# Will this change to a Trainium2 kernel pass its check?

The kernel runs 3 model parts in a row (fastc, vitl, phimoe) on the 8 cores of one Trainium2 chip. It is written with Tile and Bass and kept as a source tree under src/, which a build step joins into one file. The check builds it, runs it in the instruction-level simulator with the race detector on, and compares the outputs with a reference. The source before the change passes.

## The change

~~~diff
--- a/src/common/memory.py
+++ b/src/common/memory.py
@@ -80,6 +80,7 @@
     "vl_c": (2048, "enter", "enter"),
     "vl_rinv": (209536, "enter", "vattend"),
     "vl_up2": (12288, "enter", "enter"),
+    "ph_gb_rows": (27648, "enter", "keys"),
     "vl_b_up": (12544, "enter", "mlp"),
     "vl_PT0": (2048, "vattend", "vattend"),
     "vl_PT1": (6144, "vattend", "vattend"),
@@ -88,6 +89,8 @@
     "vl_xr": (24576, "enter", "project"),
     "vl_b_down": (35840, "vattend", "project"),
     "ph_cols": (210752, "keys", "pattend"),
+    "ph_gb": (210784, "keys", "pattend"),
+    "ph_own_rows": (211904, "keys", "leave"),
     "ident32": (210944, "keys", "pattend"),
     "ph_mask": (211456, "keys", "pattend"),
     "ph_tiles16": (211520, "keys", "keys"),
@@ -113,6 +116,7 @@
     "ph_last_hid": (60928, "mlp", "mlp"),
     "ph_share": (12800, "mlp", "pattend"),
     "ph_shares": (22528, "mlp", "pattend"),
+    "ph_y1T": (12288, "pattend", "leave"),
     "vl_y10": (10240, "pattend", "leave"),
     "ph_xT": (15680, "pattend", "pattend"),
     "ph_c": (15936, "pattend", "pattend"),
@@ -122,7 +126,6 @@
     "ph_cn": (16768, "pattend", "pattend"),
     "ph_scaled": (17280, "pattend", "pattend"),
     "ph_hT": (18304, "pattend", "pattend"),
-    "ph_res": (18816, "pattend", "leave"),
     "ph_raw": (18944, "pattend", "pattend"),
     "ph_qk": (19104, "pattend", "pattend"),
     "ph_vT": (19264, "pattend", "pattend"),
--- a/src/phimoe/attend.py
+++ b/src/phimoe/attend.py
@@ -65,7 +65,7 @@
         made = mix(m, h, own, Pn, v_new)
         done.at(m.pe.now(), m.const.ident, h.shares, h.avg, h.ones, h.diag, h.xT, h.sq, h.hT, h.wq, h.wk, h.wv, h.rot, h.raw, h.qk, h.keys, h.sT, h.ident32,
                 h.Pn, h.vT, h.v_new, h.PT, h.PT_new, h.values, m.arena.pairs[3])
-        done.at(made, h.xT, h.c, h.sq, h.res, h.root, h.diag, h.ident32, h.cn, h.cols.cols, h.scaled, h.hT, h.raw, h.qk, h.sT, h.s_new, h.mask, h.stats,
+        done.at(made, h.xT, h.c, h.sq, h.y1T, h.root, h.diag, h.ident32, h.cn, h.gb, h.scaled, h.hT, h.raw, h.qk, h.sT, h.s_new, h.mask, h.stats,
                 h.P, h.Pn, h.PT, h.PT_new, h.mix, m.arena.pairs[3])
         done.act = [h.vT, h.v_new, h.P, h.s_new, h.stats, m.const.half, m.arena.pairs[3]]
         done.pool = [h.root, m.const.half]
--- a/src/phimoe/leave.py
+++ b/src/phimoe/leave.py
@@ -11,13 +11,13 @@
     nc, pe, act = m.nc, m.pe, m.act
     ps = m.arena.bank(6)[0:ROWS, 0:256]
     with section(m, "ph_leave") as done:
-        for j in range(2):
-            nc.tensor.matmul(ps[:, 128 * j : 128 * j + 128], lhsT=h.res[:, j, :], rhs=m.const.ident[:, :], start=j == 0, stop=False)
+        for k in range(8):
+            nc.tensor.matmul(ps[:, k:256:8], lhsT=h.y1T[:, k, :], rhs=h.own_rows[:, :], start=k == 0, stop=False)
         for k in range(16):
             t = nc.tensor.matmul(ps, lhsT=h.mixT[:, k, :], rhs=h.wo[:, k, :], start=False, stop=k == 15)
         act.wait(pe.did(t))
         act.did(nc.scalar.copy(out=h.y2[:, :], in_=ps))
-        done.pe = [h.res, h.mixT, h.wo, m.const.ident, m.arena.pairs[3]]
+        done.pe = [h.y1T, h.own_rows, h.mixT, h.wo, m.arena.pairs[3]]
         done.act = [h.y2, m.arena.pairs[3]]
 def mix_to_all(h):
     return to_all(h.mix_all[:, :, :], h.mix[:, :], "R p f -> S p R f")
--- a/src/phimoe/prepare.py
+++ b/src/phimoe/prepare.py
@@ -12,13 +12,19 @@
         dve.did(g.memset(h.ones[:, :], 1.0))
         for j in range(4):
             self.tiles = dve.did(g.tensor_copy(out=h.tiles16[:, j, :], in_=c.ident[0:OWN, 0:OWN]))
+        dve.did(g.tensor_copy(out=h.own_rows[:, :], in_=c.ident[:, m.ds((m.pid_dve & 3) * 32, 32)]))
+        ps = m.arena.bank16(4)[:, 64:96].rearrange("p (k r) -> p k r", r=4)
+        for k in range(8):
+            last = nc.tensor.transpose(ps[:, k, :], h.gb_rows[:, k:1024:8], c.ident[0:4, 0:4])
+        dve.wait(m.pe.did(last))
+        self.gb = dve.did(g.tensor_copy(out=h.gb[:, :, :], in_=ps))
         dve.wait(h.cols.turn(m, 5))
         dve.wait(dve.did(g.tensor_scalar(h.rot[:, :], c.ident[:, :], cos, None, ALU.mult)))
         dve.did(g.tensor_scalar(h.rot[0:64, 64:128], c.ident[0:64, 0:64], sin[0:64, :], None, ALU.mult))
         dve.did(g.tensor_scalar(h.rot[64:128, 0:64], c.minus[64:128, 64:128], sin[64:128, :], None, ALU.mult))
     def mask(self, m, h):
         nc, pe, dve, ps = m.nc, m.pe, m.dve, m.arena.bank(4)[0:64, 0:OWN]
-        pe.wait(self.tiles)
+        pe.wait(self.tiles, self.gb)
         dve.wait(pe.did(nc.tensor.matmul(ps, lhsT=h.tiles16[:, :, :].rearrange("b h c -> b (h c)"), rhs=m.const.ident[0:OWN, 0:OWN], start=True, stop=True)))
         dve.did(nc.vector.tensor_scalar(h.mask[:, :], ps, 1.0, 1e30, ALU.subtract, ALU.mult))
 def turn_keys(m, h, blocks):
@@ -36,7 +42,7 @@
 def prepare(m, h):
     with section(m, "ph_prepare") as done:
         Constants(m, h).mask(m, h)
-        done.pe = [h.cols.rows, h.tiles16, m.const.ident, m.arena.pairs[2]]
-        done.dve = [h.ones, h.cols.cols, h.mask, h.rot, h.tiles16, m.const.ident, m.const.minus, m.arena.pairs[2]]
+        done.pe = [h.cols.rows, h.gb_rows, h.tiles16, m.const.ident, m.arena.pairs[2]]
+        done.dve = [h.ones, h.gb, h.own_rows, h.cols.cols, h.mask, h.rot, h.tiles16, m.const.ident, m.const.minus, m.arena.pairs[2]]
         done.pool = [h.ident32, h.avg, h.root, m.const.ident]
 
--- a/src/phimoe/rows.py
+++ b/src/phimoe/rows.py
@@ -21,7 +21,7 @@
     by_row = lambda x: x.unsqueeze(1).to_broadcast(one)
     dve.wait(dve.did(nc.vector.tensor_tensor(h.c[:, :, :], h.xT[:, :, :], by_row(mean), ALU.subtract)))
     squares = dve.did(nc.vector.tensor_tensor(h.sq[:, :, :], h.c[:, :, :], h.c[:, :, :], ALU.mult))
-    dve.did(nc.vector.tensor_copy(out=h.res[:, :, :], in_=y1[:, m.ds((m.pid_dve & 3) * 2, 2), :]))
+    dve.did(nc.vector.tensor_copy(out=h.y1T[:, :, :], in_=y1))
     own.up(2)
     var = m.arena.bank(7)[0:OWN, 32:33]
     pe.wait(squares)
@@ -37,7 +37,7 @@
     pe.wait(diag)
     dve.wait(pe.did(nc.tensor.matmul(roots, lhsT=h.ones[:, :], rhs=h.diag[:, :], start=True, stop=True)))
     dve.wait(dve.did(nc.vector.tensor_tensor(h.cn[:, :, :], h.c[:, :, :], by_row(roots), ALU.mult)))
-    gain, bias = (h.cols.cols[:, 16 * j : 16 * j + 16].rearrange("p (c k) -> p c k", c=2).unsqueeze(3).to_broadcast(wide) for j in range(2))
+    gain, bias = (h.gb[:, :, 2 * j : 2 * j + 2].rearrange("p k c -> p c k").unsqueeze(3).to_broadcast(wide) for j in range(2))
     dve.wait(dve.did(nc.vector.tensor_tensor(h.scaled[:, :, :, :], h.cn[:, :, :].unsqueeze(1).to_broadcast(wide), gain, ALU.mult)))
     t = dve.did(nc.vector.tensor_tensor(h.hT[:, :, :, :], h.scaled[:, :, :, :], bias, ALU.add))
     own.down(42)
--- a/src/phimoe/state.py
+++ b/src/phimoe/state.py
@@ -7,7 +7,9 @@
 class Phimoe:
     def __init__(self, m, stream):
         at, i = m.arena.at, m.ins
-        self.cols = Columns(m, "ph", [(k, i["phimoe_" + k]) for k in ("g_a", "b_a")], spare=2)
+        self.cols = Columns(m, "ph", [], spare=2)
+        self.gb_rows, self.gb = at("ph_gb_rows", [4, 1024], BF16), at("ph_gb", [128, 8, 4], F32)
+        self.own_rows = at("ph_own_rows", [128, 32], BF16)
         self.ident32 = at("ident32", [128, 128], F32)
         self.mask = at("ph_mask", [64, OWN], F32)
         self.tiles16 = at("ph_tiles16", [OWN, 4, OWN], BF16)
@@ -30,7 +32,7 @@
         self.diag = at("ph_diag", [OWN, OWN], F32)
         self.ones = at("ph_ones", [OWN, 128], F32)
         self.cn = at("ph_cn", [128, 8, OWN], F32)
-        self.res = at("ph_res", [128, 2, ROWS], BF16)
+        self.y1T = at("ph_y1T", [128, 8, ROWS], BF16)
         self.scaled = at("ph_scaled", [128, 2, 8, OWN], F32)
         self.hT = at("ph_hT", [128, 2, 8, OWN], BF16)
         self.raw = at("ph_raw", [128, 5, OWN], BF16)
@@ -49,13 +51,20 @@
         self.mixT = at("ph_mixT", [128, 16, ROWS], BF16)
         self.y2 = at("ph_y2", [ROWS, 256], BF16)
         self.y2_all = at("ph_y2_all", [ROWS, 2048], BF16)
-        self.wq = stream.add_at("ph_wq", 16, RING_AT + 7 * SLOT, i["phimoe_w_q"])
-        self.wk, self.wv, self.wo = (stream.add_at("ph_w" + c, s, RING_AT + b, i["phimoe_w_" + c], "kv") for c, s, b in (("k", 17, 0), ("v", 17, 4096), ("o", 18, 8192)))
+        self.wq, self.wk, self.wv = (self.weight(m, stream, k, s, b, i["phimoe_w_" + k]) for k, s, b in (("q", 16, 7 * SLOT), ("k", 17, 0), ("v", 17, 4096)))
+        self.wo = stream.add_at("ph_wo", 18, RING_AT + 8192, i["phimoe_w_o"])
+    @staticmethod
+    def weight(m, stream, k, slot, inner, src):
+        t = m.arena.on("ph_w" + k, [128, 16, src.shape[1]], BF16, RING_AT + inner)
+        stream.load("ph_w" + k, slot, t, [(t[:, :, :].rearrange("p (c k) n -> p c (k n)", c=2), src.rearrange("(c p k) n -> p c (k n)", p=128, k=8))], "q" if k == "q" else "kv")
+        return t
     def load_small(self, batch, m):
         q, i, r = m.nc.sync, m.ins, self.cols.n - 2
         table = m.nc.inline_tensor(m.np.array([[r == 7] for r in range(8)], dtype="float32"), name="ph_last_core")
         batch.load(q, self.flag, (self.flag[:, :], table[m.ds(m.pid, 1), :].to_broadcast([128, 1])))
         self.cols.load(batch, q, [(self.cols.rows[r + j : r + j + 1, c : c + 64], i[k]) for j, k in enumerate(("phimoe_cos", "phimoe_sin")) for c in (0, 64)])
+    def load_late(self, batch, q, ins):
+        batch.load(q, self.gb_rows, *[(self.gb_rows[2 * j : 2 * j + 2, :], ins["phimoe_" + k].rearrange("(c n) -> c n", c=2)) for j, k in enumerate(("g_a", "b_a"))])
     def load(self, m, done):
         for t, k in ((self.keys, "phimoe_k_past"), (self.values, "phimoe_v_past")):
             batch = Batch(m, done, k)
--- a/src/schedule.py
+++ b/src/schedule.py
@@ -57,7 +57,7 @@
     with opened(m, outs, 2, "aside") as cc:
         cc.point_to_point(m, plan, outs)
     stream.start(7, 13, 14)
-    v.load_late(m)
+    v.load_late(m, h)
     with opened(m, [v.mix_got[:, :, :]], 1) as cc:
         vl_attend.attend(m, v)
         cc.send(vl_attend.to_owners(v))
--- a/src/vitl/last.py
+++ b/src/vitl/last.py
@@ -17,7 +17,7 @@
         done.at(pe.now(), h.last_got, v.up[0])
         x = m.arena.bank(7)[:, 0:256]
         for k in range(8):
-            last = nc.tensor.transpose(x[:, ROWS * k : ROWS * k + ROWS], v.xb[rows, 128 * k : 128 * k + 128], h.ident32[rows, rows])
+            last = nc.tensor.transpose(x[:, ROWS * k : ROWS * k + ROWS], v.xb[rows, k:1024:8], h.ident32[rows, rows])
         dve.wait(pe.did(last))
         kept = dve.did(nc.vector.tensor_scalar(h.last_x[:, :], x, h.flag[:, 0:1], None, ALU.mult))
         own.up(1)
@@ -25,7 +25,7 @@
         share = m.arena.bank(6)[:, 128:384]
         for k in range(8):
             for j in range(4):
-                last = nc.tensor.matmul(share[:, ROWS * k : ROWS * k + ROWS], lhsT=v.down[0][:, j, 128 * k : 128 * k + 128], rhs=h.last_hid[:, j, :], start=j == 0, stop=j == 3)
+                last = nc.tensor.matmul(share[:, ROWS * k : ROWS * k + ROWS], lhsT=v.down[0][:, j, k:1024:8], rhs=h.last_hid[:, j, :], start=j == 0, stop=j == 3)
         dve.wait(pe.did(last), kept)
         made = dve.did(nc.vector.scalar_tensor_tensor(h.share[:, :], share, 1 / SLOPE, h.last_x[:, :], ALU.mult, ALU.add))
         done.at(pe.now(), v.xb, h.ident32, v.down[0], h.last_hid, m.arena.pairs[3])
--- a/src/vitl/state.py
+++ b/src/vitl/state.py
@@ -53,11 +53,12 @@
         rows = lambda k, h: ins[f"vitl_{k}_a"][512 * h : 512 * h + 512].rearrange("(p k) -> p k", k=4)
         batch.load(q, self.gb16, *[(self.gb16[:, j, 4 * h : 4 * h + 4], rows(k, h)) for j, k in enumerate("gb") for h in range(2)])
         batch.load(q, self.bv, (self.bv[:, :], ins["vitl_b_v"].unsqueeze(0)))
-    def load_late(self, m):
+    def load_late(self, m, h):
         q, i = m.nc.sync, m.ins
         with section(m, "vl_load_late") as done:
             batch = Batch(m, done, "late")
             batch.load(q, self.b_o, (self.b_o[0:1, :], i["vitl_b_o"].unsqueeze(0)))
             batch.load(q, self.b_down, (self.b_down[:, :], i["vitl_b_down"].unsqueeze(0).to_broadcast([128, 1024])))
+            h.load_late(batch, q, i)
             batch.end()
 
~~~

## Review

The diff adds ph_gb_rows at 27648, ph_gb at 210784, ph_own_rows at 211904 and ph_y1T at 12288, and removes ph_res. The table in src/common/memory.py decides what shares those bytes. Which entries of the table lie beside the four new ones, over which phases, and what does the table's header say about its two phase names?

~~~text
$ cat -n src/common/memory.py | sed -n '1,80p'
1	STAGES = ("start", "ffn1", "heads", "attend", "conv", "ffn2", "out",
2	          "enter", "vattend", "keys", "project", "mlp",
3	          "pattend", "leave")
4	SLAB = 212_000
5	RING_AT, SLOT, RING = 61_440, 16_384, 8
6	FIXED_AT = RING_AT + RING * SLOT
7	PLAN = {
8	    "ident": (0, "start", "leave"),
9	    "minus": (256, "start", "keys"),
10	    "pick": (512, "start", "project"),
11	    "half": (1856, "start", "pattend"),
12	    "fc_early_rows": (2048, "start", "ffn1"),
13	    "fc_up_rows_f1": (6144, "start", "ffn1"),
14	    "fc_up_rows_f2": (7168, "start", "ffn1"),
15	    "fc_taps_rows": (3072, "start", "heads"),
16	    "fc_rows": (2432, "start", "heads"),
17	    "fc_bias_rows": (4096, "start", "ffn2"),
18	    "fc_angles": (9216, "start", "ffn1"),
19	    "fc_mix_got": (16000, "start", "conv"),
20	    "fc_n_stats": (18048, "start", "out"),
21	    "fc_n_mv": (18112, "start", "out"),
22	    "fc_n_rstd": (18144, "start", "out"),
23	    "fc_n_xn0": (18176, "start", "out"),
24	    "fc_n_xn1": (19200, "start", "out"),
25	    "fc_mask": (32704, "start", "conv"),
26	    "fc_xin0": (32768, "start", "ffn1"),
27	    "fc_xin1": (33792, "start", "ffn1"),
28	    "fc_rinv": (60896, "start", "attend"),
29	    "tops": (210976, "start", "vattend"),
30	    "fc_early_cols": (2304, "ffn1", "ffn1"),
31	    "fc_b_ups_f1": (2880, "ffn1", "ffn1"),
32	    "fc_b_ups_f2": (2944, "ffn1", "ffn2"),
33	    "fc_cols": (2688, "ffn1", "ffn2"),
34	    "fc_taps_cols": (3328, "ffn1", "heads"),
35	    "fc_trig": (8192, "ffn1", "ffn1"),
36	    "fc_x": (9856, "ffn1", "out"),
37	    "fc_hT": (20224, "ffn1", "ffn2"),
38	    "fc_diag": (21568, "ffn1", "conv"),
39	    "fc_trigT": (30784, "ffn1", "heads"),
40	    "fc_rot": (31424, "ffn1", "heads"),
41	    "fc_hid": (34816, "ffn1", "ffn1", "ffn2", "ffn2"),
42	    "fc_wqk": (40960, "ffn1", "heads"),
43	    "fc_qT": (53760, "ffn1", "attend"),
44	    "fc_kT": (56352, "ffn1", "attend"),
45	    "fc_V": (58912, "ffn1", "attend"),
46	    "fc_raw": (13952, "heads", "heads"),
47	    "fc_straight": (35328, "heads", "heads"),
48	    "fc_turned": (36608, "heads", "heads"),
49	    "fc_qk": (49152, "heads", "attend"),
50	    "fc_v0": (51712, "heads", "attend"),
51	    "fc_v1": (52736, "heads", "attend"),
52	    "fc_mix_send": (13952, "attend", "conv"),
53	    "fc_PT0": (32768, "attend", "attend"),
54	    "fc_PT1": (36224, "attend", "attend"),
55	    "fc_rest": (60256, "attend", "attend"),
56	    "fc_part": (60768, "attend", "attend"),
57	    "fc_bc_g_out": (6144, "conv", "out"),
58	    "fc_bc_b_out": (7168, "conv", "out"),
59	    "fc_gate": (32768, "conv", "conv"),
60	    "fc_u": (35456, "conv", "conv"),
61	    "vl_c_all0": (51200, "conv", "enter"),
62	    "vl_c_all1": (56320, "conv", "enter"),
63	    "vl_rows": (208896, "conv", "ffn2"),
64	    "vl_bv": (209984, "conv", "out"),
65	    "vl_gb16": (209408, "conv", "out"),
66	    "ph_rows": (210496, "conv", "keys"),
67	    "ph_flag": (209440, "conv", "mlp"),
68	    "vl_V": (13952, "ffn2", "vattend"),
69	    "vl_b_o": (25600, "ffn2", "project"),
70	    "fc_y00": (40960, "ffn2", "vattend"),
71	    "vl_qT": (43008, "ffn2", "vattend"),
72	    "vl_kT": (47104, "ffn2", "vattend"),
73	    "vl_cols": (209152, "ffn2", "project"),
74	    "vl_gain": (209920, "ffn2", "ffn2"),
75	    "vl_bv2": (210240, "ffn2", "enter"),
76	    "fc_cT0": (16064, "out", "enter"),
77	    "fc_cT1": (16704, "out", "enter"),
78	    "fc_y01": (41984, "out", "vattend"),
79	    "vl_bias": (209952, "out", "enter"),
80	    "vl_c": (2048, "enter", "enter"),
~~~

Lines 1-80 gave half of the answer: SLAB is 212000, keys lies after vattend and before project, ph_rows starts at 210496, tops at 210976 ends with vattend. The header does not explain the phase pairs. Which later entries lie around 210784, 211904, 27648 and 12288, and does the code below check overlaps of bytes and phases?

~~~text
$ cat -n src/common/memory.py | sed -n '80,159p'
80	    "vl_c": (2048, "enter", "enter"),
81	    "vl_rinv": (209536, "enter", "vattend"),
82	    "vl_up2": (12288, "enter", "enter"),
83	    "vl_b_up": (12544, "enter", "mlp"),
84	    "vl_PT0": (2048, "vattend", "vattend"),
85	    "vl_PT1": (6144, "vattend", "vattend"),
86	    "vl_mix_send": (18432, "vattend", "project"),
87	    "vl_mix_got": (20480, "vattend", "mlp"),
88	    "vl_xr": (24576, "enter", "project"),
89	    "vl_b_down": (35840, "vattend", "project"),
90	    "ph_cols": (210752, "keys", "pattend"),
91	    "ident32": (210944, "keys", "pattend"),
92	    "ph_mask": (211456, "keys", "pattend"),
93	    "ph_tiles16": (211520, "keys", "keys"),
94	    "ph_rot": (211648, "keys", "pattend"),
95	    "ph_avg": (14912, "keys", "pattend"),
96	    "ph_ones": (15168, "keys", "pattend"),
97	    "vl_mixT": (22528, "project", "project"),
98	    "vl_xb": (31744, "project", "leave"),
99	    "vl_n_stats": (37888, "project", "project"),
100	    "vl_n_mv": (27648, "project", "project"),
101	    "vl_n_rstd": (27680, "project", "project"),
102	    "vl_shift": (27712, "project", "project"),
103	    "vl_n_xn0": (38016, "project", "project"),
104	    "vl_hT": (40096, "project", "pattend"),
105	    "ph_last_send": (59392, "project", "mlp"),
106	    "vl_down3": (43008, "keys", "leave"),
107	    "ph_last_got": (28672, "project", "mlp"),
108	    "vl_hid0": (2048, "mlp", "leave"),
109	    "vl_hid1": (4096, "mlp", "leave"),
110	    "vl_hid2": (6144, "mlp", "leave"),
111	    "vl_hid3": (8192, "mlp", "leave"),
112	    "ph_last_x": (59904, "mlp", "mlp"),
113	    "ph_last_hid": (60928, "mlp", "mlp"),
114	    "ph_share": (12800, "mlp", "pattend"),
115	    "ph_shares": (22528, "mlp", "pattend"),
116	    "vl_y10": (10240, "pattend", "leave"),
117	    "ph_xT": (15680, "pattend", "pattend"),
118	    "ph_c": (15936, "pattend", "pattend"),
119	    "ph_sq": (16448, "pattend", "pattend"),
120	    "ph_diag": (16704, "pattend", "pattend"),
121	    "ph_root": (13312, "keys", "pattend"),
122	    "ph_cn": (16768, "pattend", "pattend"),
123	    "ph_scaled": (17280, "pattend", "pattend"),
124	    "ph_hT": (18304, "pattend", "pattend"),
125	    "ph_res": (18816, "pattend", "leave"),
126	    "ph_raw": (18944, "pattend", "pattend"),
127	    "ph_qk": (19104, "pattend", "pattend"),
128	    "ph_vT": (19264, "pattend", "pattend"),
129	    "ph_v_new": (19296, "pattend", "pattend"),
130	    "ph_sT": (19552, "pattend", "pattend"),
131	    "ph_s_new": (20064, "pattend", "pattend"),
132	    "ph_P": (20128, "pattend", "pattend"),
133	    "ph_Pn": (21216, "pattend", "pattend"),
134	    "ph_PT": (21760, "pattend", "pattend"),
135	    "ph_PT_new": (22016, "pattend", "pattend"),
136	    "ph_stats": (22144, "pattend", "pattend"),
137	    "ph_mix": (22176, "pattend", "leave"),
138	    "ph_mix_all": (26624, "pattend", "leave"),
139	    "vl_y11": (10752, "pattend", "leave"),
140	    "vl_y12": (11264, "leave", "leave"),
141	    "vl_y13": (11776, "leave", "leave"),
142	    "vl_y14": (12032, "leave", "leave"),
143	    "ph_mixT": (13376, "leave", "leave"),
144	    "ph_y2": (14400, "leave", "leave"),
145	    "ph_y2_all": (27648, "leave", "leave"),
146	}
147	def verify(sizes):
148	    index = STAGES.index
149	    spans = [(name, at, at + sizes[name], index(held[i]), index(held[i + 1])) for name, (at, *held) in PLAN.items() for i in range(0, len(held), 2)]
150	    for i, (name, lo, hi, first, last) in enumerate(spans):
151	        assert hi <= RING_AT or lo >= FIXED_AT + SLOT and hi <= SLAB, name
152	        for other, lo2, hi2, first2, last2 in spans[i + 1 :]:
153	            apart = hi <= lo2 or hi2 <= lo or last < first2 or last2 < first
154	            assert apart, f"{name} and {other} want the same bytes at the same time"
~~~

Lines 80-154 answered: verify asserts that any two entries lie apart in bytes or in stages, so an overlap in both stops the build. Candidate hazards: vl_y14 from 12032 against ph_y1T at 12288, ph_gb_rows against ph_last_got at 28672, the y1 layout change missed somewhere, an unwaited load. The diff uses y1 in src/phimoe/rows.py; where does y1 come from, and do any other readers depend on feature order?

~~~text
$ cat -n src/phimoe/rows.py | sed -n '1,60p'
1	from src.common.exchange import to_all
2	from src.common.names import ALU
3	from src.phimoe.config import EPS, OWN, ROWS
4	def shares_to_all(h):
5	    return to_all(h.shares[:, :, :], h.share[:, :], "R p f -> S p R f")
6	def rows(m, h, own):
7	    nc, pe, dve, pool = m.nc, m.pe, m.dve, m.pool
8	    half, wide, one = m.pid_dve & 1, [128, 2, 8, OWN], [128, 8, OWN]
9	    y1 = m.arena.bank(6)[:, 0:256]
10	    for r in range(8):
11	        last = nc.tensor.matmul(y1, lhsT=m.const.ident[:, :], rhs=h.shares[:, r, :], start=r == 0, stop=r == 7)
12	    y1 = y1.rearrange("p (k t) -> p k t", t=ROWS)
13	    dve.wait(pe.did(last))
14	    t = dve.did(nc.vector.tensor_copy(out=h.xT[:, :, :], in_=y1[:, :, m.ds(half * OWN, OWN)]))
15	    own.up(1)
16	    mean = m.arena.bank(7)[:, 0:OWN]
17	    pe.wait(t)
18	    for k in range(8):
19	        last = nc.tensor.matmul(mean, lhsT=h.avg[:, :], rhs=h.xT[:, k, :], start=k == 0, stop=k == 7)
20	    dve.wait(pe.did(last))
21	    by_row = lambda x: x.unsqueeze(1).to_broadcast(one)
22	    dve.wait(dve.did(nc.vector.tensor_tensor(h.c[:, :, :], h.xT[:, :, :], by_row(mean), ALU.subtract)))
23	    squares = dve.did(nc.vector.tensor_tensor(h.sq[:, :, :], h.c[:, :, :], h.c[:, :, :], ALU.mult))
24	    dve.did(nc.vector.tensor_copy(out=h.res[:, :, :], in_=y1[:, m.ds((m.pid_dve & 3) * 2, 2), :]))
25	    own.up(2)
26	    var = m.arena.bank(7)[0:OWN, 32:33]
27	    pe.wait(squares)
28	    for k in range(8):
29	        last = nc.tensor.matmul(var, lhsT=h.sq[:, k, :], rhs=h.avg[:, 0:1], start=k == 0, stop=k == 7)
30	    dve.wait(pe.did(last))
31	    pool.wait(dve.did(nc.vector.tensor_scalar(h.root[0:OWN, 0:1], var, EPS, None, ALU.add)))
32	    dve.wait(pool.did(nc.gpsimd.tensor_tensor(h.root[:, 1:2], h.root[:, 0:1], m.const.half[:, 0:1], ALU.pow)))
33	    diag = dve.did(nc.vector.tensor_scalar(h.diag[:, :], h.ident32[0:OWN, 0:OWN], h.root[0:OWN, 1:2], None, ALU.mult))
34	    own.up(1)
35	    own.down(6)
36	    roots = m.arena.bank(7)[:, 64 : 64 + OWN]
37	    pe.wait(diag)
38	    dve.wait(pe.did(nc.tensor.matmul(roots, lhsT=h.ones[:, :], rhs=h.diag[:, :], start=True, stop=True)))
39	    dve.wait(dve.did(nc.vector.tensor_tensor(h.cn[:, :, :], h.c[:, :, :], by_row(roots), ALU.mult)))
40	    gain, bias = (h.cols.cols[:, 16 * j : 16 * j + 16].rearrange("p (c k) -> p c k", c=2).unsqueeze(3).to_broadcast(wide) for j in range(2))
41	    dve.wait(dve.did(nc.vector.tensor_tensor(h.scaled[:, :, :, :], h.cn[:, :, :].unsqueeze(1).to_broadcast(wide), gain, ALU.mult)))
42	    t = dve.did(nc.vector.tensor_tensor(h.hT[:, :, :, :], h.scaled[:, :, :, :], bias, ALU.add))
43	    own.down(42)
44	    return t
~~~

Lines 6-44 of src/phimoe/rows.py answered: y1 sums h.shares, whose slices carry whatever feature order src/vitl/last.py gives; xT and cn carry that order on, mean and var do not depend on it, and gain and bias follow it. The diff's new transposes lie in src/phimoe/prepare.py. Which engine is g, and what stands before the transposes and reads cos and sin?

~~~text
$ cat -n src/phimoe/prepare.py | sed -n '1,60p'
1	from src.common.engines import section
2	from src.common.names import ALU
3	from src.phimoe.config import OWN
4	class Constants:
5	    def __init__(self, m, h):
6	        nc, dve, pool, c = m.nc, m.dve, m.pool, m.const
7	        g, r = nc.vector, h.cols.n - 2
8	        cos, sin = h.cols.cols[:, r : r + 1], h.cols.cols[:, r + 1 : r + 2]
9	        pool.did(nc.gpsimd.tensor_copy(out=h.ident32[:, :], in_=c.ident[:, :]))
10	        for t, value in ((h.avg, 1 / 1024), (h.root, 1.0)):
11	            pool.did(nc.gpsimd.memset(t[:, :], value))
12	        dve.did(g.memset(h.ones[:, :], 1.0))
13	        for j in range(4):
14	            self.tiles = dve.did(g.tensor_copy(out=h.tiles16[:, j, :], in_=c.ident[0:OWN, 0:OWN]))
15	        dve.wait(h.cols.turn(m, 5))
16	        dve.wait(dve.did(g.tensor_scalar(h.rot[:, :], c.ident[:, :], cos, None, ALU.mult)))
17	        dve.did(g.tensor_scalar(h.rot[0:64, 64:128], c.ident[0:64, 0:64], sin[0:64, :], None, ALU.mult))
18	        dve.did(g.tensor_scalar(h.rot[64:128, 0:64], c.minus[64:128, 64:128], sin[64:128, :], None, ALU.mult))
19	    def mask(self, m, h):
20	        nc, pe, dve, ps = m.nc, m.pe, m.dve, m.arena.bank(4)[0:64, 0:OWN]
21	        pe.wait(self.tiles)
22	        dve.wait(pe.did(nc.tensor.matmul(ps, lhsT=h.tiles16[:, :, :].rearrange("b h c -> b (h c)"), rhs=m.const.ident[0:OWN, 0:OWN], start=True, stop=True)))
23	        dve.did(nc.vector.tensor_scalar(h.mask[:, :], ps, 1.0, 1e30, ALU.subtract, ALU.mult))
24	def turn_keys(m, h, blocks):
25	    nc, pe, act = m.nc, m.pe, m.act
26	    with section(m, "ph_keys") as done:
27	        for j in blocks:
28	            b = j % 2
29	            ps = m.arena.bank16(b)
30	            for n in range(8):
31	                t = nc.tensor.transpose(ps[:, n * 128 : n * 128 + 128], h.keys[:, 4 * j + n // 2, n % 2, :], m.const.ident[:, :])
32	            act.wait(pe.did(t))
33	            t = act.did(nc.scalar.copy(out=h.keys[:, 4 * j : 4 * j + 4, :, :].rearrange("p b t k -> p (b t k)"), in_=ps))
34	            done.at(t, h.keys, m.arena.pairs[0])
35	        done.pe = [h.keys, m.const.ident, m.arena.pairs[0]]
36	def prepare(m, h):
37	    with section(m, "ph_prepare") as done:
38	        Constants(m, h).mask(m, h)
39	        done.pe = [h.cols.rows, h.tiles16, m.const.ident, m.arena.pairs[2]]
40	        done.dve = [h.ones, h.cols.cols, h.mask, h.rot, h.tiles16, m.const.ident, m.const.minus, m.arena.pairs[2]]
41	        done.pool = [h.ident32, h.avg, h.root, m.const.ident]
~~~

The lines answered: g is nc.vector, cos and sin come from columns r and r + 1, and the new transposes would stand ahead of h.cols.turn; in these lines nothing waits on PE for the gb_rows load. The diff changes y1's order through the slices of v.xb and v.down[0] from which last_x and share are made. Where are last_x, last_hid, share, xb, v.b_down and y14 made, placed and read?

~~~text
$ grep -rnE 'last_hid|last_x|last_got|last_send|\.shares?\b|b_down|vl_y1|load_late|\.y1\b|def section|class Batch|class Columns|class Stream|def add_at|def load\(' src
src/vitl/last.py:13:                last = nc.tensor.matmul(ps[j], lhsT=v.up[0][:, k, 128 * j : 128 * j + 128], rhs=h.last_got[:, k, :], start=k == 0, stop=k == 7)
src/vitl/last.py:16:            hid = act.did(nc.scalar.activation(out=h.last_hid[:, j, :], in_=ps[j], func=ACT.Silu, scale=SLOPE, bias=v.b_up[:, j : j + 1]))
src/vitl/last.py:17:        done.at(pe.now(), h.last_got, v.up[0])
src/vitl/last.py:22:        kept = dve.did(nc.vector.tensor_scalar(h.last_x[:, :], x, h.flag[:, 0:1], None, ALU.mult))
src/vitl/last.py:28:                last = nc.tensor.matmul(share[:, ROWS * k : ROWS * k + ROWS], lhsT=v.down[0][:, j, 128 * k : 128 * k + 128], rhs=h.last_hid[:, j, :], start=j == 0, stop=j == 3)
src/vitl/last.py:30:        made = dve.did(nc.vector.scalar_tensor_tensor(h.share[:, :], share, 1 / SLOPE, h.last_x[:, :], ALU.mult, ALU.add))
src/vitl/last.py:31:        done.at(pe.now(), v.xb, h.ident32, v.down[0], h.last_hid, m.arena.pairs[3])
src/vitl/last.py:32:        done.at(hid, h.last_hid, v.b_up, m.arena.pairs[3])
src/vitl/last.py:33:        done.at(made, h.last_x, h.flag, h.share, m.arena.pairs[3])
src/vitl/mlp.py:43:                y1 = v.y1[self.piece]
src/vitl/project.py:47:        sent = dve.did(nc.vector.tensor_copy(out=h.last_send[:, :, :], in_=v.hT[:, :, LAST : LAST + ROWS]))
src/vitl/project.py:48:        done.at(sent, h.last_send)
src/vitl/project.py:50:            dve.did(nc.vector.tensor_tensor(v.xb[:, cols], ps, v.b_down[:, cols], ALU.add))
src/vitl/project.py:53:        done.dve = [v.mixT, v.cols.cols, v.xb, v.b_down, v.shift, *s.own(), *s.xn, *m.arena.pairs[1:3]]
src/vitl/project.py:56:    cc.from_core(m, 7, h.last_got[:, :, :], h.last_send[:, :, :])
src/vitl/state.py:30:        self.b_down = at("vl_b_down", [128, 1024], BF16)
src/vitl/state.py:36:        self.y1 = [at(f"vl_y1{i}", [128, width], BF16) for i, (_, width, _) in enumerate(PIECES)]
src/vitl/state.py:51:    def load(self, batch, q, ins):
src/vitl/state.py:56:    def load_late(self, m):
src/vitl/state.py:58:        with section(m, "vl_load_late") as done:
src/vitl/state.py:61:            batch.load(q, self.b_down, (self.b_down[:, :], i["vitl_b_down"].unsqueeze(0).to_broadcast([128, 1024])))
src/schedule.py:60:    v.load_late(m)
src/schedule.py:69:    with opened(m, [h.last_got[:, :, :]], 1, "last") as cc:
src/schedule.py:72:    with opened(m, [h.shares[:, :, :]], 1) as cc:
src/schedule.py:75:    stream.start(16, 17, 18, behind=(h.shares,))
src/schedule.py:82:        store(out=rows[:, 0, cols], in_=v.y1[i][:, :])
src/schedule.py:84:    y1 = [(h.y1_all[i][:, :, :], v.y1[i][:, :]) for i in range(len(PIECES))]
src/common/engines.py:26:def section(m, name):
src/common/stream.py:7:class Batch:
src/common/stream.py:10:    def load(self, queue, tensor, *moves):
src/common/stream.py:17:class Stream:
src/common/stream.py:26:    def add_at(self, name, slot, offset, src, group=None):
src/common/stream.py:30:    def load(self, name, slot, tensor, moves, group=None):
src/common/columns.py:2:class Columns:
src/common/columns.py:13:    def load(self, batch, queue, more=()):
src/common/memory.py:89:    "vl_b_down": (35840, "vattend", "project"),
src/common/memory.py:105:    "ph_last_send": (59392, "project", "mlp"),
src/common/memory.py:107:    "ph_last_got": (28672, "project", "mlp"),
src/common/memory.py:112:    "ph_last_x": (59904, "mlp", "mlp"),
src/common/memory.py:113:    "ph_last_hid": (60928, "mlp", "mlp"),
(56 lines in all)
~~~

The grep answered in part: b_down enters xb at project.py:50, last_x and last_hid meet in last.py, y1 widths come from PIECES at vitl/state.py:36; last_got's writer is a message from core 7. The diff edits src/schedule.py:60. In what order do load_late, prepare, last_got's opening, the leave code and stream starts come, and which h is in scope at line 60?

~~~text
$ cat -n src/schedule.py | sed -n '28,107p'
28	    with opened(m, [f.qT[0:64, :], f.kT[0:64, :]], 2) as cc:
29	        queries_keys(m, f)
30	        cc.send(*to_heads(f))
31	    with opened(m, [f.V[:, :, 0:64]], 3, "values") as cc:
32	        values(m, f)
33	        cc.send(*values_to_heads(f))
34	    other_diagonals(m, f)
35	    stream.start(3, 4, 5, 6, behind=(f.kT, f.V))
36	    with opened(m, [f.mix_got[0:84, :, :]], 1) as cc:
37	        fc_attend.attend(m, f)
38	        cc.send(fc_attend.to_owners(f))
39	    stream.start(8, 9, behind=(f.mix_got,))
40	    load_small(m, f, v, h)
41	    with opened(m, [c[:, :, :, :] for c in v.c_all], 2) as cc:
42	        conv(m, f)
43	        stream.start(10, 11)
44	        ffn(m, f, f.x, "f2", f.f2up, f.f2down, Fold(m, v), then_out(m, f), 5)
45	        turn_out(m, f, 0)
46	        cc.send(to_next(f, v, 0))
47	        second_group(m, f)
48	        fold_bias_now(m, v)
49	        turn_keys(m, h, (0, 1))
50	        turn_out(m, f, 1)
51	        cc.send(to_next(f, v, 1))
52	def vitl(m, f, v, h, stream, y0_all):
53	    turn_bias(m, v)
54	    enter(m, v)
55	    stream.start(12, behind=v.c_all)
56	    plan, outs = rows_plan(f, v, y0_all)
57	    with opened(m, outs, 2, "aside") as cc:
58	        cc.point_to_point(m, plan, outs)
59	    stream.start(7, 13, 14)
60	    v.load_late(m)
61	    with opened(m, [v.mix_got[:, :, :]], 1) as cc:
62	        vl_attend.attend(m, v)
63	        cc.send(vl_attend.to_owners(v))
64	    store_rows(m, f, y0_all)
65	    prepare(m, h)
66	    turn_keys(m, h, (2, 3))
67	    stream.start(15, behind=(v.mix_got,))
68	    own = Own(m, v)
69	    with opened(m, [h.last_got[:, :, :]], 1, "last") as cc:
70	        project(m, v, h)
71	        last_to_all(m, h, cc)
72	    with opened(m, [h.shares[:, :, :]], 1) as cc:
73	        last_mlp(m, v, h, own)
74	        cc.send(shares_to_all(h))
75	    stream.start(16, 17, 18, behind=(h.shares,))
76	    return own
77	def phimoe(m, v, h, own):
78	    store = m.nc.sync.dma_start
79	    rows = m.outs[1][:, :].rearrange("(r p) f -> p r f", p=128)
80	    def y1_out(i):
81	        cols = slice(PIECES[i][0], PIECES[i][0] + PIECES[i][1])
82	        store(out=rows[:, 0, cols], in_=v.y1[i][:, :])
83	        store(out=rows[:, 1:8, cols], in_=h.y1_all[i][:, 1:8, :])
84	    y1 = [(h.y1_all[i][:, :, :], v.y1[i][:, :]) for i in range(len(PIECES))]
85	    with opened(m, [out for out, _ in y1[:2]], 2, "aside") as cc:
86	        ph_attend.attend(m, h, own)
87	        cc.gather(m, *y1[:2])
88	    with opened(m, [h.mix_all[:, :, :]], 1) as cc:
89	        cc.send(mix_to_all(h))
90	    with opened(m, [*(out for out, _ in y1[2:]), h.y2_all[:, :]], len(PIECES) - 1, "aside") as cc:
91	        rest(m, v, own, 32 - own.k)
92	        cc.gather(m, y1[2])
93	        collect(m, h)
94	        rest(m, v, own, 64)
95	        leave(m, h)
96	        cc.gather(m, *y1[3:], (y2_of_all(h), h.y2[:, :]))
97	    for _ in on_core_0(m, SP):
98	        for i in range(len(PIECES)):
99	            y1_out(i)
100	        store(out=m.outs[2][:, 0:256], in_=h.y2[:, :])
101	        store(out=m.outs[2][:, 256:2048], in_=h.y2_all[:, 256:2048])
102	def run(m):
103	    y0_all = m.nc.dram_tensor("y0_all", [1280, 512], BF16)
104	    stream = Stream(m)
105	    f, v, h = Fastc(m, stream), Vitl(m, stream), Phimoe(m, stream)
106	    m.arena.check()
107	    with in_written_order(m):
~~~

The schedule answered: in vitl h is the Phimoe argument, load_late runs at line 60, prepare at 65, last_got opens at 69, and leave follows rest in phimoe. The new load must be waited by PE, and q, k and v weights now go through Stream.load. In src/common/stream.py, how does Batch signal its end, and do add_at and load differ in layout or counting?

~~~text
$ cat -n src/common/stream.py | sed -n '1,70p'
1	from src.common.engines import section, whole
2	from src.common.memory import RING, RING_AT, SLOT
3	from src.common.names import BF16
4	def hold(m, tensors):
5	    if tensors:
6	        m.nc.sync.keepalive_nop([m.nc.sync.lower_ap(whole(t)) for t in tensors])
7	class Batch:
8	    def __init__(self, m, done, name):
9	        self.done, self.sem, self.count, self.tensors = done, m.tc.alloc_semaphore("in_" + name), 0, []
10	    def load(self, queue, tensor, *moves):
11	        for out, src in moves:
12	            queue.dma_start(out=out, in_=src).then_inc(self.sem, 16)
13	        self.count += 16 * len(moves)
14	        self.tensors.append(tensor)
15	    def end(self):
16	        self.done.more[(self.sem, self.count)] = self.tensors
17	class Stream:
18	    def __init__(self, m):
19	        self.m, self.loads, self.sems = m, {}, {}
20	    def add(self, name, slot, inner, src, group=None):
21	        t = self.place(name, slot, inner, src.shape[0] // 128, src.shape[1])
22	        self.load(name, slot, t, [(t[:, :, :], src.rearrange("(k p) n -> p k n", p=128))], group)
23	        return t
24	    def place(self, name, slot, inner, k, n):
25	        return self.m.arena.on(name, [128, k, n], BF16, RING_AT + (slot % RING) * SLOT + inner)
26	    def add_at(self, name, slot, offset, src, group=None):
27	        t = self.m.arena.on(name, [128, src.shape[0] // 128, src.shape[1]], BF16, offset)
28	        self.load(name, slot, t, [(t[:, :, :], src.rearrange("(k p) n -> p k n", p=128))], group)
29	        return t
30	    def load(self, name, slot, tensor, moves, group=None):
31	        self.loads.setdefault(slot, []).append((group or name, tensor, moves))
32	    def start(self, *slots, behind=()):
33	        with section(self.m, "load") as done:
34	            hold(self.m, behind)
35	            self.emit(done, *slots)
36	            next(iter(done.more.values())).extend(behind)
37	    def emit(self, done, *slots, first=None):
38	        for s in slots:
39	            groups = {}
40	            for group, tensor, moves in self.loads.pop(s):
41	                groups.setdefault(group, []).append((tensor, moves))
42	            for n, (group, loads) in enumerate(groups.items()):
43	                if first is not None and n >= first:
44	                    self.loads.setdefault(s, []).extend((group, *load) for load in loads)
45	                    continue
46	                sem, count = self.sem(s, group), 0
47	                for tensor, moves in loads:
48	                    for out, src in moves:
49	                        self.m.nc.sync.dma_start(out=out, in_=src).then_inc(sem, 16)
50	                        count += 16
51	                done.more[(sem, count)] = [tensor for tensor, _ in loads]
52	    def sem(self, slot, group):
53	        place, groups = slot % RING, self.sems.setdefault(slot % RING, {})
54	        names = groups.setdefault(slot, [])
55	        if group not in names:
56	            names.append(group)
57	        n = names.index(group)
58	        if (place, n) not in self.sems:
59	            self.sems[place, n] = self.m.tc.alloc_semaphore(f"in_{place}_{n}")
60	        return self.sems[place, n]
~~~

stream.py answered: Batch.end records (sem, count) with the tensors in done.more, 16 per move; add_at places a tensor and then calls load itself, load files the moves it is given, and emit counts 16 per DMA for both (lines 26-31, 46-51). The grep named section in src/common/engines.py. What does section do with done.more and done.pe?

~~~text
$ cat -n src/common/engines.py | sed -n '1,75p'
1	from contextlib import contextmanager
2	class Line:
3	    def __init__(self, sem, engine):
4	        self.engine, self.sem, self.n, self.seen = engine, sem, 0, {}
5	    def did(self, ins):
6	        ins.then_inc(self.sem, 1)
7	        self.n += 1
8	        return self, self.n
9	    def wait(self, *ticks):
10	        for tick in ticks:
11	            if tick is None:
12	                continue
13	            line, n = tick
14	            if self.seen.get(line, 0) < n:
15	                self.engine.wait_ge(line.sem, n)
16	                self.seen[line] = n
17	    def now(self):
18	        return self, self.n
19	class Done:
20	    def __init__(self):
21	        self.pe, self.act, self.dve, self.pool, self.more = [], [], [], [], {}
22	    def at(self, tick, *tensors):
23	        line, n = tick
24	        self.more.setdefault((line.sem, n), []).extend(tensors)
25	@contextmanager
26	def section(m, name):
27	    lines = {"pe": m.pe, "act": m.act, "dve": m.dve, "pool": m.pool}
28	    for line in lines.values():
29	        line.n, line.seen = 0, {}
30	    done, table = Done(), {}
31	    with m.tc.tile_critical(name=name, done=table):
32	        yield done
33	        for key, line in lines.items():
34	            tensors = getattr(done, key)
35	            assert line.n > 0 or not tensors, (name, key)
36	            if line.n:
37	                table.setdefault((line.sem, line.n), []).extend(whole(t) for t in tensors)
38	        for key, tensors in done.more.items():
39	            table.setdefault(key, []).extend(whole(t) for t in tensors)
40	def whole(t):
41	    return t[(slice(None),) * len(t.shape)]
42	class Banks:
43	    def __init__(self, m, banks):
44	        self.m, self.banks, self.turn, self.free = m, banks, 0, {}
45	    def take(self):
46	        b = self.banks[self.turn % len(self.banks)]
47	        self.turn += 1
48	        self.m.pe.wait(self.free.get(b))
49	        return b
50	    def give(self, b, tick):
51	        self.free[b] = tick
~~~

engines.py answered in part: section hands the table of (sem, count) to tile_critical at line 31 and fills it at lines 37 and 39; how Tile turns it into waits is not in these lines. New hazard: ph_y1T starts at 12288, inside pattend, and vl_b_up lies at 12544 until mlp in the table, while rows.py calls own.up in pattend. The schedule's Own leads to src/vitl/mlp.py: does up read v.b_up?

~~~text
$ cat -n src/vitl/mlp.py | sed -n '1,66p'
1	from src.common.engines import Banks, section
2	from src.common.names import ACT, ALU
3	from src.common.norms import in_turn
4	from src.vitl.config import PIECES, SLOPE
5	class Own:
6	    def __init__(self, m, v):
7	        self.m, self.v, self.t, self.piece, self.k = m, v, 0, 0, 0
8	    def begin(self, done):
9	        self.done, self.banks, self.made, self.used = done, Banks(self.m, (0, 1, 2, 3)), {}, {}
10	    def end(self):
11	        for tick, tensor in self.used.values():
12	            self.done.at(tick, tensor)
13	    def use(self, tick, *tensors):
14	        for t in tensors:
15	            self.used[tick[0], id(t)] = tick, t
16	    def up(self, n):
17	        m, v, nc = self.m, self.v, self.m.nc
18	        for t in range(self.t, self.t + n):
19	            b, w = self.banks.take(), v.up[t // 8]
20	            ps = m.arena.bank(b)[:, 0:128]
21	            for i, k in enumerate(in_turn(8)):
22	                last = nc.tensor.matmul(ps, lhsT=w[:, k, t % 8 * 128 : t % 8 * 128 + 128], rhs=v.hT[:, k, :], start=i == 0, stop=i == 7)
23	            ready = m.pe.did(last)
24	            m.act.wait(ready)
25	            self.made[t] = m.act.did(nc.scalar.activation(out=v.hid[t // 8][:, t % 8, :], in_=ps, func=ACT.Silu, scale=SLOPE, bias=v.b_up[:, t : t + 1]))
26	            self.banks.give(b, self.made[t])
27	            self.use(ready, w, v.hT, m.arena.pairs[b // 2])
28	            self.use(self.made[t], v.hid[t // 8], v.b_up, m.arena.pairs[b // 2])
29	        self.t += n
30	    def down(self, n):
31	        m, v, nc = self.m, self.v, self.m.nc
32	        for i in range(n):
33	            (first, width, b), k = PIECES[self.piece], self.k
34	            ps, pair = m.arena.bank(b)[:, 0:width], m.arena.pairs[b // 2]
35	            m.pe.wait(self.made.get(k), None if k else self.banks.free.get(b))
36	            last = nc.tensor.matmul(ps, lhsT=v.hid[k // 8][:, k % 8, :], rhs=v.down[k // 8][:, k % 8, first : first + width], start=k == 0, stop=k == 31)
37	            self.k = (k + 1) % 32
38	            if k % 8 == 7 or i == n - 1:
39	                ready = m.pe.did(last)
40	                self.use(ready, v.hid[k // 8], v.down[k // 8], pair)
41	            if k == 31:
42	                m.dve.wait(ready)
43	                y1 = v.y1[self.piece]
44	                made = m.dve.did(nc.vector.scalar_tensor_tensor(y1[:, :], ps, 1 / SLOPE, v.xb[:, first : first + width], ALU.mult, ALU.add))
45	                self.use(made, y1, v.xb, pair)
46	                self.piece += 1
47	def rest(m, v, own, n):
48	    with section(m, "vl_rest") as done:
49	        own.begin(done)
50	        own.down(n)
51	        own.end()
~~~

mlp.py line 25 answered: up reads v.b_up[:, t : t + 1] on act, and rows.py calls own.up(2) right after the y1T copy, so b_up is still live in pattend although the table ends it at mlp. Which shapes have b_up and ROWS, who else calls up, and where does the arena define at, on and check?

~~~text
$ grep -rnE 'vl_b_up|^ROWS|^ROWS, |ROWS =|OWN =|own\.up\(|def (at|on|check|verify|bank|bank16|place)\(|class Arena|PIECES =|verify\(|add_dep|alloc_tile|\.tile\(|b_up\b|own\.(begin|end)\(' src
src/vitl/config.py:3:OWN = 128
src/vitl/config.py:6:PIECES = ((0, 256, 4), (256, 256, 0), (512, 256, 2), (768, 128, 5), (896, 128, 4))
src/vitl/last.py:8:        own.begin(done)
src/vitl/last.py:9:        own.up(12)
src/vitl/last.py:16:            hid = act.did(nc.scalar.activation(out=h.last_hid[:, j, :], in_=ps[j], func=ACT.Silu, scale=SLOPE, bias=v.b_up[:, j : j + 1]))
src/vitl/last.py:23:        own.up(1)
src/vitl/last.py:32:        done.at(hid, h.last_hid, v.b_up, m.arena.pairs[3])
src/vitl/last.py:34:        own.up(15)
src/vitl/last.py:35:        own.end()
src/vitl/mlp.py:25:            self.made[t] = m.act.did(nc.scalar.activation(out=v.hid[t // 8][:, t % 8, :], in_=ps, func=ACT.Silu, scale=SLOPE, bias=v.b_up[:, t : t + 1]))
src/vitl/mlp.py:28:            self.use(self.made[t], v.hid[t // 8], v.b_up, m.arena.pairs[b // 2])
src/vitl/mlp.py:49:        own.begin(done)
src/vitl/mlp.py:51:        own.end()
src/vitl/project.py:9:    nc, dve, b = m.nc, m.dve, v.cols.at["b_up"]
src/vitl/project.py:15:            dve.did(nc.vector.tensor_copy(out=v.b_up[:, t : t + n], in_=twice[:, m.ds(u * 4, n)]))
src/vitl/project.py:16:        done.dve = [v.cols.cols, v.up2, v.b_up]
src/vitl/state.py:11:        keys = ["g_m", "b_m", "b_up", "b_q", "b_k"]
src/vitl/state.py:50:        self.b_up = at("vl_b_up", [128, 32], F32)
src/common/arena.py:4:class Arena:
src/common/arena.py:10:    def at(self, name, shape, dtype):
src/common/arena.py:16:    def on(self, name, shape, dtype, offset):
src/common/arena.py:19:    def check(self):
src/common/arena.py:21:        verify(self.sizes)
src/common/arena.py:22:    def bank(self, i):
src/common/arena.py:24:    def bank16(self, i):
src/common/engines.py:22:    def at(self, tick, *tensors):
src/common/stream.py:24:    def place(self, name, slot, inner, k, n):
src/common/memory.py:83:    "vl_b_up": (12544, "enter", "mlp"),
src/common/memory.py:147:def verify(sizes):
src/phimoe/config.py:1:ROWS, WIDTH = 32, 2048
src/phimoe/config.py:2:OWN = 16
src/phimoe/rows.py:15:    own.up(1)
src/phimoe/rows.py:25:    own.up(2)
src/phimoe/rows.py:34:    own.up(1)
src/phimoe/attend.py:61:        own.begin(done)
src/phimoe/attend.py:72:        own.end()
src/build.py:181:    def place(name):
src/fastc/config.py:3:ROWS, GROUPS = 84, 2
src/fastc/config.py:5:OWN_ROWS = (slice(HALO, ROWS), slice(0, ROWS - HALO))
src/fastc/state.py:57:    def b_up(self, tag, t):
(41 lines in all)
~~~

The grep answered: b_up is [128, 32] F32, ROWS is 32, the calls of up cover 28 columns in last.py and 4 in rows.py, so columns 28-31 are read in pattend; own.begin and end stand at attend.py:61-72. Whether that makes a cycle of slots, a refusal or a race depends on src/common/arena.py. How do at and on place a tile, and does any slot release exist?

~~~text
$ cat -n src/common/arena.py | sed -n '1,40p'
1	from src.common.memory import FIXED_AT, PLAN, RING_AT, SLAB, SLOT, verify
2	from src.common.names import BF16, F32
3	BANK = 512
4	class Arena:
5	    def __init__(self, nc):
6	        self.nc, self.sizes = nc, {}
7	        self.base = (nc.sbuf_base + 31) // 32 * 32
8	        self.slab = nc.alloc_sbuf_tensor("slab", [128, SLAB // 4], F32)
9	        self.pairs = [nc.alloc_psum_tensor(f"banks{2 * i}{2 * i + 1}", [128, 2, BANK], F32) for i in range(4)]
10	    def at(self, name, shape, dtype):
11	        size = 4 if dtype == F32 else 2
12	        for n in shape[1:]:
13	            size *= n
14	        self.sizes[name] = size
15	        return self.nc.alloc_sbuf_tensor_at(name, shape, dtype, offset=self.base + PLAN[name][0])
16	    def on(self, name, shape, dtype, offset):
17	        assert RING_AT <= offset < FIXED_AT + SLOT
18	        return self.nc.alloc_sbuf_tensor_at(name, shape, dtype, offset=self.base + offset)
19	    def check(self):
20	        assert self.sizes.keys() == PLAN.keys(), self.sizes.keys() ^ PLAN.keys()
21	        verify(self.sizes)
22	    def bank(self, i):
23	        return self.pairs[i // 2][:, i % 2, :]
24	    def bank16(self, i):
25	        return self.bank(i).bitcast(BF16)
~~~

arena.py answered: at and on place their tensors at fixed offsets with alloc_sbuf_tensor_at, and no slot release stands there. What do the pages in docs say of unordered accesses, stale tensors, and overlaps inside a tile_critical: race report, bad read or refusal?

~~~text
$ grep -rnE '[Rr]ace|tile_critical|overlap|stale|alloc_sbuf_tensor_at|uninitiali|unwritten' docs
(library or docs, not printed)
~~~

How the checker words an unordered access or an overlap inside one section stays open. Decided from printed lines: ph_y1T covers bytes 12656-12671 of vl_b_up, which act still reads in rows. No wait in rows.py orders the DVE copy with those reads. What does the check report for the changed kernel?

## Verdict

1. The change stores all of y1 in ph_y1T, [128, 8, 32] BF16: 8*32*2 = 512 bytes, 12288-12799. The old ph_res lay at 18816.
2. vl_b_up is [128, 32] F32: 12544 + 32*4 = 12672. PLAN ends it at mlp, so verify (memory.py:147-154) sees no overlap.
3. Its use lasts longer. last.py calls up with 12+1+15 = 28; rows.py:15, 25, 34 add 1+2+1. mlp.py:25 therefore reads columns 28-31, bytes 12656-12671, on act beside the rows code. The old ph_res kept clear of them.
4. The copy into y1T at rows.py:24 runs on DVE. The preceding DVE waits name PE and DVE ticks, none of act. The activations wait for their PE matmuls; before these matmuls PE has waited for nothing in rows (column 28), for xT (29-30) or for squares (31), not for this copy. So column 28's read and the copy are unordered, as are those of columns 29-31. This weighs most: a race, and a wrong bias if the copy comes first.
5. y1 order: the p*8+k layout appears in last.py, the weights, gb and own_rows; no mismatch was found. Loads filed by Stream.load and by add_at are counted alike, 16 per DMA, in emit (stream.py:26-50).
6. ph_gb_rows, 27648-29695, meets ph_last_got, but the stages differ and prepare precedes its opening (schedule.py:65, 69). Tile's wait for the load and for that release was not read: open, likely sound.
7. Open: strided PSUM output in leave, and whether the build objects first.

Forecast: data race.

## The check

~~~text
tile_stack_fastc_vitl_phimoe.py: 39 modules, 2016 lines
E   concourse.bass_interp.WorkerRaceCondition: Worker process crashed during simulation: 1 (exit code 1), 2 (exit code 1), 3 (exit code 1), 4 (exit code 1), 5 (exit code 1), 6 (exit code 1), 7 (exit code 1), 8 (exit code 1)
E   Worker 1 raised bass_rust.RaceCondition: Single-core race (core 0)
E   WRITE(timed_kernel/ph_y1T_252) without proper synchronization with prior op READ(timed_kernel/vl_b_up_220) which is Activation instruction #229, but this WRITE is only synchronized with Activation instructions through #228.
E   Prior Instruction I-4619 : ACT Activation wait:S[did_pe]>=302 out=[dt.bfloat16@timed_kernel/vl_hid3_201_set+512:[[1024, 128], [1, 128]]] in=[dt.float32@banks01_set:[[1024, 128], [1, 128]], dt.float32@timed_kernel/vl_b_up_220_set+28:[[32, 128], [1, 1]], 1.702, 0] func=ActivationFunctionType.Silu  update:S[did_act]++1 layer=timed_kernel
E   Current Instruction I-4633 : DVE TensorCopy wait:S[did_pe]>=302 out=[dt.bfloat16@timed_kernel/ph_y1T_252_set:[[256, 128], [1, 256]]] in=[dt.float32@banks67_set:[[1024, 128], [1, 256]]]  update:S[did_dve]++1 layer=timed_kernel
E   Prior READ AP: PhysicalAccessPattern(ap=[[32, 128], [1, 1]], offset=28, dtype=dt.float32, dynamic_ap_info=None, memref='timed_kernel/vl_b_up_220', memsetref='timed_kernel/vl_b_up_220_set', shape_register=None, bass_ap=None)
E   Current WRITE AP: PhysicalAccessPattern(ap=[[256, 128], [1, 256]], offset=0, dtype=dt.bfloat16, dynamic_ap_info=None, memref='timed_kernel/ph_y1T_252', memsetref='timed_kernel/ph_y1T_252_set', shape_register=None, bass_ap=None)
E   Shadow view of prior READ:1961
E   Shadow view of current WRITE:1973
E   Prior Instruction Traceback:
E     File "test_sim_stack_fastc_vitl_phimoe.py", line 1161, in test_tile_stack_fastc_vitl_phimoe
E       _rtest()
E     File "test_sim_stack_fastc_vitl_phimoe.py", line 867, in test_tile_stack_fastc_vitl_phimoe
E       _ret = tile_stack_fastc_vitl_phimoe_kernel(tc, ins, outs)
E     File "src/main.py:12, in tile_stack_fastc_vitl_phimoe_kernel
E       schedule__run(common_machine__Machine(tc, ins, outs))
E     File "src/schedule.py:109, in schedule__run
E       schedule__phimoe(m, v, h, schedule__vitl(m, f, v, h, stream, y0_all))
E     File "src/schedule.py:86, in schedule__phimoe
E       phimoe_attend__attend(m, h, own)
E     File "src/phimoe/attend.py:62, in phimoe_attend__attend
E       qk, v_new = phimoe_qkv__qkv(m, h, own, phimoe_rows__rows(m, h, own))
E     File "src/phimoe/rows.py:15, in phimoe_rows__rows
E       own.up(1)
E     File "src/vitl/mlp.py:25, in up
E       self.made[t] = m.act.did(nc.scalar.activation(out=v.hid[t // 8][:, t % 8, :], in_=ps, func=common_names__ACT.Silu, scale=vitl_config__SLOPE, bias=v.b_up[:, t : t + 1]))
E   Current Instruction Traceback:
E     File "test_sim_stack_fastc_vitl_phimoe.py", line 1161, in test_tile_stack_fastc_vitl_phimoe
E       _rtest()
E     File "test_sim_stack_fastc_vitl_phimoe.py", line 867, in test_tile_stack_fastc_vitl_phimoe
E       _ret = tile_stack_fastc_vitl_phimoe_kernel(tc, ins, outs)
E     File "src/main.py:12, in tile_stack_fastc_vitl_phimoe_kernel
E       schedule__run(common_machine__Machine(tc, ins, outs))
E     File "src/schedule.py:109, in schedule__run
E       schedule__phimoe(m, v, h, schedule__vitl(m, f, v, h, stream, y0_all))
E     File "src/schedule.py:86, in schedule__phimoe
E       phimoe_attend__attend(m, h, own)
E     File "src/phimoe/attend.py:62, in phimoe_attend__attend
E       qk, v_new = phimoe_qkv__qkv(m, h, own, phimoe_rows__rows(m, h, own))
E     File "src/phimoe/rows.py:24, in phimoe_rows__rows
E       dve.did(nc.vector.tensor_copy(out=h.y1T[:, :, :], in_=y1))
E   caused by RuntimeError: in instruction I-4633: OpDebugInfo(OpDebugInfoData { op_name: None, tensorizer_id: None, filename: Some("tile_stack_fastc_vitl_phimoe.py"), lineno: Some(1202), bass_funcname: Some("phimoe_rows__rows"), kernel_name: Some("test_tile_stack_fastc_vitl_phimoe:timed_kernel"), 
E   (The other workers' errors are in this exception's `raised`, and on stderr.)
1 failed
~~~

## Finding the cause

The run reported WRITE(ph_y1T) at rows.py:24 unordered with act's READ(vl_b_up) at offset 28, from rows.py:15. The PLAN lines printed show 35840-40095 with no entry after project. Which shapes and readers have the neighbours there: b_down, xb, n_stats, hT?

~~~text
$ grep -rnE '\.b_down\b|"vl_xb"|vl_n|"vl_hT"|"ph_y2_all"|vl_down3|"ph_y1T"' src
src/vitl/project.py:50:            dve.did(nc.vector.tensor_tensor(v.xb[:, cols], ps, v.b_down[:, cols], ALU.add))
src/vitl/project.py:53:        done.dve = [v.mixT, v.cols.cols, v.xb, v.b_down, v.shift, *s.own(), *s.xn, *m.arena.pairs[1:3]]
src/vitl/state.py:30:        self.b_down = at("vl_b_down", [128, 1024], BF16)
src/vitl/state.py:31:        self.xb = at("vl_xb", [128, 1024], F32)
src/vitl/state.py:32:        self.norm = Norm(m, "vl_n", 128, 1, 1024)
src/vitl/state.py:34:        self.hT = at("vl_hT", [128, 8, 128], BF16)
src/vitl/state.py:44:        self.down = [stream.place(f"vl_down{j}", 12 + j, 0, 8, 1024) for j in range(3)] + [at("vl_down3", [128, 8, 1024], BF16)]
src/vitl/state.py:61:            batch.load(q, self.b_down, (self.b_down[:, :], i["vitl_b_down"].unsqueeze(0).to_broadcast([128, 1024])))
src/common/memory.py:101:    "vl_xb": (31744, "project", "leave"),
src/common/memory.py:102:    "vl_n_stats": (37888, "project", "project"),
src/common/memory.py:103:    "vl_n_mv": (27648, "project", "project"),
src/common/memory.py:104:    "vl_n_rstd": (27680, "project", "project"),
src/common/memory.py:106:    "vl_n_xn0": (38016, "project", "project"),
src/common/memory.py:107:    "vl_hT": (40096, "project", "pattend"),
src/common/memory.py:109:    "vl_down3": (43008, "keys", "leave"),
src/common/memory.py:119:    "ph_y1T": (12288, "pattend", "leave"),
src/common/memory.py:148:    "ph_y2_all": (27648, "leave", "leave"),
src/phimoe/state.py:35:        self.y1T = at("ph_y1T", [128, 8, ROWS], BF16)
src/phimoe/state.py:53:        self.y2_all = at("ph_y2_all", [ROWS, 2048], BF16)
~~~

The place of ph_y1T must be free from its write in rows until its read in leave. Who writes, reads and releases y1T and xb in the changed tree, and in which sections?

~~~text
$ grep -rnE '\by1T\b|\bv\.xb\b|self\.xb\b|y1_all' src
src/vitl/last.py:20:            last = nc.tensor.transpose(x[:, ROWS * k : ROWS * k + ROWS], v.xb[rows, k:1024:8], h.ident32[rows, rows])
src/vitl/last.py:31:        done.at(pe.now(), v.xb, h.ident32, v.down[0], h.last_hid, m.arena.pairs[3])
src/vitl/mlp.py:44:                made = m.dve.did(nc.vector.scalar_tensor_tensor(y1[:, :], ps, 1 / SLOPE, v.xb[:, first : first + width], ALU.mult, ALU.add))
src/vitl/mlp.py:45:                self.use(made, y1, v.xb, pair)
src/vitl/project.py:50:            dve.did(nc.vector.tensor_tensor(v.xb[:, cols], ps, v.b_down[:, cols], ALU.add))
src/vitl/project.py:53:        done.dve = [v.mixT, v.cols.cols, v.xb, v.b_down, v.shift, *s.own(), *s.xn, *m.arena.pairs[1:3]]
src/vitl/state.py:31:        self.xb = at("vl_xb", [128, 1024], F32)
src/schedule.py:83:        store(out=rows[:, 1:8, cols], in_=h.y1_all[i][:, 1:8, :])
src/schedule.py:84:    y1 = [(h.y1_all[i][:, :, :], v.y1[i][:, :]) for i in range(len(PIECES))]
src/phimoe/rows.py:24:    dve.did(nc.vector.tensor_copy(out=h.y1T[:, :, :], in_=y1))
src/phimoe/state.py:26:        self.y1_all = [m.arena.on(f"ph_y1_all{i}", [128, 8, width], BF16, RING_AT + 2 * SLOT + 16 * first)
src/phimoe/state.py:35:        self.y1T = at("ph_y1T", [128, 8, ROWS], BF16)
src/phimoe/leave.py:15:            nc.tensor.matmul(ps[:, k:256:8], lhsT=h.y1T[:, k, :], rhs=h.own_rows[:, :], start=k == 0, stop=False)
src/phimoe/leave.py:20:        done.pe = [h.y1T, h.own_rows, h.mixT, h.wo, m.arena.pairs[3]]
src/phimoe/attend.py:68:        done.at(made, h.xT, h.c, h.sq, h.y1T, h.root, h.diag, h.ident32, h.cn, h.gb, h.scaled, h.hT, h.raw, h.qk, h.sT, h.s_new, h.mask, h.stats,
~~~

The greps answered: b_down is [128, 1024] BF16, read in project alone; xb is [128, 1024] F32 and ends at 31744 + 4*1024 = 35840; y1T is written in rows and read in leave. So 35840 + 512 = 36352 lies below n_stats at 37888. Does the check pass with ph_y1T moved to 35840?

The message names the DVE write of ph_y1T (rows.py:24) as unordered with the ACT read of vl_b_up at offset 28 (rows.py:15, up, mlp.py:25). The change's PLAN line puts ph_y1T at 12288; with 8*32*2 = 512 bytes it covers vl_b_up at 12544-12671. PLAN ends vl_b_up at mlp, so verify accepts it, but the calls of up in last.py cover 28 columns and those in rows.py the other 4, columns 28-31, which are read in pattend. Activation 229 waits for did_pe 302, and so does the copy, and DVE knows act only through 228. The reads of columns 29-31 (lines 25 and 34) follow the copy in the written order but are not ordered with it, so they could read y1 bytes. Bytes 35840-36351 belonged to vl_b_down, whose one reader is in project, which is complete before.

~~~diff
--- a/src/common/memory.py
+++ b/src/common/memory.py
@@ -116,7 +116,7 @@
     "ph_last_hid": (60928, "mlp", "mlp"),
     "ph_share": (12800, "mlp", "pattend"),
     "ph_shares": (22528, "mlp", "pattend"),
-    "ph_y1T": (12288, "pattend", "leave"),
+    "ph_y1T": (35840, "pattend", "leave"),
     "vl_y10": (10240, "pattend", "leave"),
     "ph_xT": (15680, "pattend", "pattend"),
     "ph_c": (15936, "pattend", "pattend"),
~~~

The race between ph_y1T and vl_b_up should disappear, verify should accept the new place, and the kernel likely passes with all outputs equal to the reference. The remaining doubt is the strided PSUM output of the residual matmuls in leave, whose semantics were not read.

~~~text
tile_stack_fastc_vitl_phimoe.py: 39 modules, 2016 lines
Relative error of output 0 in the simulator: 3.701e-03
Relative error of output 1 in the simulator: 4.550e-03
Relative error of output 2 in the simulator: 5.669e-03
1 passed
~~~

## Why

The change puts ph_y1T at 12288 in src/common/memory.py; its 512 bytes cover vl_b_up, 128 bytes from 12544. PLAN ends vl_b_up at mlp, so verify let ph_y1T lie there from pattend on, yet own.up in src/phimoe/rows.py still has act read vl_b_up (src/vitl/mlp.py:25). The DVE copy at rows.py:24 was not ordered after the read from rows.py:15: the first run raised RaceCondition between WRITE(ph_y1T) and READ(vl_b_up), Activation instruction #229, with the write synchronized only through #228. With ph_y1T moved to 35840, the sole edit, the second run passed.

In these versions PLAN ends vl_b_up at mlp although rows.py has it read in pattend: ph_y1T over those bytes passed verify and raced, while ph_res at 18816 and ph_y1T at 35840, both clear of them, held.

Read before the verdict: src/common/memory.py:1-80, src/common/memory.py:80-159, src/phimoe/rows.py:1-60, src/phimoe/prepare.py:1-60, src/schedule.py:28-107, src/common/stream.py:1-70, src/common/engines.py:1-75, src/vitl/mlp.py:1-66, src/common/arena.py:1-40.
